# Will this change to a Trainium2 kernel pass its check?

The kernel runs 3 model parts in a row (internlm, longf, tinymoe) on the 8 cores of one Trainium2 chip. It is written with Tile and Bass and kept as a source tree under src/, which a build step joins into one file. The check builds it, runs it in the instruction-level simulator with the race detector on, and compares the outputs with a reference. The source before the change passes.

## The change

~~~diff
--- a/src/common/softmax.py
+++ b/src/common/softmax.py
@@ -1,8 +1,13 @@
 from src.common.matmul import accumulate
 from src.common.types import ACT, ALU, X
 SECOND = 10
+POOLED = (0, 3)
 def ring(k, name, u, n):
     return getattr(k.t, name if u < SECOND else name + "2")[:, u % 2, 0:n]
+def counted(u):
+    return sum((v in POOLED) == (u in POOLED) for v in range(u + 1))
+def weighed(k, engine, u):
+    engine.wait_ge(k.s.nw if u in POOLED else k.s.nm, counted(u))
 def scores_pe(k, u, s, parts, masks, free):
     pe = k.nc.tensor
     for sem, value in free:
@@ -17,22 +22,25 @@
 def exp_act(k, u, s, n):
     act = k.nc.scalar
     if u >= 2:
-        act.wait_ge(k.s.nm, u - 1)
+        weighed(k, act, u - 2)
     act.wait_ge(k.s.mx, u + 1)
     act.activation(ring(k, "p", u, n), s[:, 0:n], ACT.Exp, bias=k.t.stat[:, u, 0:1], accum_out=k.t.stat[:, u, 1:2]).then_inc(k.s.ex, 1)
-def weigh_dve(k, u, n):
-    dve = k.nc.vector
-    dve.wait_ge(k.s.ex, u + 1)
-    dve.reciprocal(k.t.stat[:, u, 2:3], k.t.stat[:, u, 1:2]).then_inc(k.s.rc, 1)
+def reciprocal_dve(k, u):
+    k.nc.vector.wait_ge(k.s.ex, u + 1)
+    k.nc.vector.reciprocal(k.t.stat[:, u, 2:3], k.t.stat[:, u, 1:2]).then_inc(k.s.rc, 1)
+def weigh(k, u, n):
+    engine, nm = (k.nc.gpsimd, k.s.nw) if u in POOLED else (k.nc.vector, k.s.nm)
+    if u not in POOLED:
+        reciprocal_dve(k, u)
     if u >= 2:
-        dve.wait_ge(k.s.pt, u - 1)
-    dve.wait_ge(k.s.rc, u + 1)
-    dve.tensor_scalar(ring(k, "pn", u, n), ring(k, "p", u, n), k.t.stat[:, u, 2:3], None, ALU.mult).then_inc(k.s.nm, 1)
+        engine.wait_ge(k.s.pt, u - 1)
+    engine.wait_ge(k.s.rc, u + 1)
+    engine.tensor_scalar(ring(k, "pn", u, n), ring(k, "p", u, n), k.t.stat[:, u, 2:3], None, ALU.mult).then_inc(nm, 1)
 def turn_pe(k, u, n, bank, free):
     pe = k.nc.tensor
     for sem, value in free:
         pe.wait_ge(sem, value)
-    pe.wait_ge(k.s.nm, u + 1)
+    weighed(k, pe, u)
     for lo in range(0, n, 128):
         last = pe.transpose(bank[:, lo : lo + 128], ring(k, "pn", u, n)[:, lo : lo + 128], k.t.ident)
     last.then_inc(k.s.pt, 1)
--- a/src/internlm/attend.py
+++ b/src/internlm/attend.py
@@ -28,8 +28,8 @@
 def exp_act(k, u):
     both(k.nc.scalar, u, k.s.mx)
     softmax.exp_act(k, u, where(k, u)[3], where(k, u)[2])
-def weigh_dve(k, u):
-    softmax.weigh_dve(k, u, where(k, u)[2])
+def weigh(k, u):
+    softmax.weigh(k, u, where(k, u)[2])
 def turn_pe(k, u):
     free = [(k.s.ex, 9)] if u == 9 else [(k.s.te, u), (k.s.ke, 2 if u < GROUP else 3)]
     softmax.turn_pe(k, u, where(k, u)[2], where(k, u)[4], free)
--- a/src/internlm/plan.py
+++ b/src/internlm/plan.py
@@ -14,7 +14,7 @@
     "x": (A, (128, 5, 2048), BF), "wq": (A + 20480, (128, 16, 256), BF), "wk": (A + 28672, (128, 16, 128), BF), "wv": (A + 32768, (128, 16, 128), BF),
     "wo": (W, (128, 16, 512), BF), "mixT": (W + 16384, (128, 2, 8, 2, 128), BF), "mixT0": (W + 24576, (128, 8, 2, 64), BF),
 }
-LOCAL = "idl con sq tx xe acc rp ra ve kt ke sc mx ex rc nm pt te pv me ob yb0 oo ys nt nv".split()
+LOCAL = "idl con sq tx xe acc rp ra ve kt ke sc mx ex rc nm nw pt te pv me ob yb0 oo ys nt nv".split()
 REMOTE = ["x1r0", "x1t0", "x1t1", "y0r"]
 SENT = ["x1s", "x1s0", "y0s"]
 def rows_of_x(k, i):
--- a/src/longf/attend.py
+++ b/src/longf/attend.py
@@ -21,8 +21,8 @@
     softmax.max_dve(k, u, scores_bank(k, u), where(u)[2])
 def exp_act(k, u):
     softmax.exp_act(k, u, scores_bank(k, u), where(u)[2])
-def weigh_dve(k, u):
-    softmax.weigh_dve(k, u, where(u)[2])
+def weigh(k, u):
+    softmax.weigh(k, u, where(u)[2])
 def turn_pe(k, u):
     softmax.turn_pe(k, u, where(u)[2], k.bank16[4 - 2 * (u % 2)], [(k.s.te, u - 1)])
 def turned_act(k, u):
--- a/src/order/attention.py
+++ b/src/order/attention.py
@@ -1,4 +1,4 @@
-from src.common import consts, warm
+from src.common import consts, softmax, warm
 from src.common.routes import IDS, rank
 from src.internlm import attend, gather, heads, norm, output, plan, project, turn
 from src.internlm.config import MATES
@@ -46,69 +46,70 @@
     attend.scores_pe(k, 0)
     attend.scores_pe(k, 1)
     project.pe(k, 2, 12, 16)
-    project.pe(k, 3, 0, 6)
+    project.pe(k, 3, 0, 4)
     attend.turn_pe(k, 0)
-    project.pe(k, 3, 6, 8)
+    project.pe(k, 3, 4, 6)
     attend.turn_pe(k, 1)
     attend.mix_pe(k, 0)
-    project.pe(k, 3, 8, 9)
+    project.pe(k, 3, 6, 9)
     heads.pe(k, 2)
     attend.mix_pe(k, 1)
     project.pe(k, 3, 9, 12)
     attend.scores_pe(k, 2)
     attend.scores_pe(k, 3)
     project.pe(k, 3, 12, 16)
+    attend.turn_pe(k, 2)
     turn.pe(k, 4)
-    attend.turn_pe(k, 2)
-    project.pe(k, 4, 0, 2)
     attend.turn_pe(k, 3)
     attend.mix_pe(k, 2)
     heads.pe(k, 3)
-    project.pe(k, 4, 2, 6)
     attend.mix_pe(k, 3)
     attend.scores_pe(k, 4)
     attend.scores_pe(k, 5)
-    project.pe(k, 4, 6, 11)
+    project.pe(k, 4, 0, 5)
+    attend.turn_pe(k, 4)
+    project.pe(k, 4, 5, 7)
+    attend.turn_pe(k, 5)
+    attend.mix_pe(k, 4)
+    project.pe(k, 4, 7, 8)
+    attend.mix_pe(k, 5)
     attend.scores_pe(k, 6)
     attend.scores_pe(k, 7)
-    attend.turn_pe(k, 4)
-    project.pe(k, 4, 11, 14)
-    attend.turn_pe(k, 5)
-    attend.mix_pe(k, 4)
-    project.pe(k, 4, 14, 16)
-    attend.mix_pe(k, 5)
+    project.pe(k, 4, 8, 16)
     by_half(k, k.nc.tensor, first_pe, second_pe)
 def first_pe(k):
     s = k.s
-    for b in range(2):
-        output.next_pe(k, 0, b, (s.ex, 6))
-    for u in (6, 7):
-        attend.turn_pe(k, u)
-        attend.mix_pe(k, u)
+    output.next_pe(k, 0, 0, (s.ex, 6))
+    attend.turn_pe(k, 6)
+    output.next_pe(k, 0, 1, (s.ex, 6))
+    attend.turn_pe(k, 7)
     heads.pe(k, 4)
+    attend.mix_pe(k, 6)
+    attend.mix_pe(k, 7)
     attend.scores_pe(k, 8)
     attend.scores_pe(k, 9)
     for b in range(2):
         output.next_pe(k, 1, b, (s.yb0, b + 1))
     attend.turn_pe(k, 8)
+    attend.turn_pe(k, 9)
     attend.mix_pe(k, 8)
-    attend.turn_pe(k, 9)
+    attend.mix_pe(k, 9)
     lproject.pe(k, 0, 0, (s.yb0, 4))
-    attend.mix_pe(k, 9)
     lproject.pe(k, 1, 1, (s.ex, 10))
 def second_pe(k):
     s = k.s
-    for u in (6, 7):
-        attend.turn_pe(k, u)
-        attend.mix_pe(k, u)
+    attend.turn_pe(k, 6)
+    attend.turn_pe(k, 7)
+    attend.mix_pe(k, 6)
+    attend.mix_pe(k, 7)
     heads.pe(k, 4)
     attend.scores_pe(k, 8)
     attend.scores_pe(k, 9)
     output.next_pe(k, 0, 0, (s.ex, 6))
     attend.turn_pe(k, 8)
+    attend.turn_pe(k, 9)
+    output.next_pe(k, 0, 1, (s.ex, 6))
     attend.mix_pe(k, 8)
-    output.next_pe(k, 0, 1, (s.ex, 6))
-    attend.turn_pe(k, 9)
     attend.mix_pe(k, 9)
     lproject.pe(k, 0, 1, (s.yb0, 2))
     output.next_pe(k, 1, 0, (s.ld, 1))
@@ -128,26 +129,26 @@
     attend.exp_act(k, 0)
     attend.exp_act(k, 1)
     norm.last_act(k)
+    attend.turned_act(k, 0)
     project.value_act(k, 2)
-    attend.turned_act(k, 0)
     attend.turned_act(k, 1)
     heads.act(k, 2)
     attend.exp_act(k, 2)
     attend.exp_act(k, 3)
+    attend.turned_act(k, 2)
     project.value_act(k, 3)
-    attend.turned_act(k, 2)
     attend.turned_act(k, 3)
     heads.act(k, 3)
     attend.exp_act(k, 4)
     attend.exp_act(k, 5)
     attend.turned_act(k, 4)
+    attend.turned_act(k, 5)
     attend.exp_act(k, 6)
     attend.exp_act(k, 7)
-    attend.turned_act(k, 5)
+    project.value_act(k, 4)
     attend.turned_act(k, 6)
     attend.turned_act(k, 7)
     heads.act(k, 4)
-    project.value_act(k, 4)
     attend.exp_act(k, 8)
     attend.exp_act(k, 9)
     attend.turned_act(k, 8)
@@ -171,31 +172,31 @@
     turn.dve(k, 3, 1)
     attend.max_dve(k, 0)
     attend.max_dve(k, 1)
+    softmax.reciprocal_dve(k, 0)
     project.products_dve(k, 2)
-    attend.weigh_dve(k, 0)
-    attend.weigh_dve(k, 1)
+    attend.weigh(k, 1)
     attend.mixed_dve(k, 0)
     attend.mixed_dve(k, 1)
     attend.max_dve(k, 2)
     attend.max_dve(k, 3)
+    attend.weigh(k, 2)
+    softmax.reciprocal_dve(k, 3)
     project.products_dve(k, 3)
     project.sums(k, 3, 1, k.nc.vector)
-    attend.weigh_dve(k, 2)
     turn.dve(k, 4, 0)
-    attend.weigh_dve(k, 3)
-    turn.dve(k, 4, 1)
     attend.mixed_dve(k, 2)
     attend.mixed_dve(k, 3)
     attend.max_dve(k, 4)
     attend.max_dve(k, 5)
-    attend.weigh_dve(k, 4)
+    attend.weigh(k, 4)
+    attend.weigh(k, 5)
+    turn.dve(k, 4, 1)
+    attend.mixed_dve(k, 4)
+    attend.mixed_dve(k, 5)
     attend.max_dve(k, 6)
     attend.max_dve(k, 7)
-    attend.weigh_dve(k, 5)
-    attend.mixed_dve(k, 4)
-    attend.weigh_dve(k, 6)
-    attend.weigh_dve(k, 7)
-    attend.mixed_dve(k, 5)
+    attend.weigh(k, 6)
+    attend.weigh(k, 7)
     project.products_dve(k, 4)
     project.sums(k, 4, 1, k.nc.vector)
     by_half(k, k.nc.vector, first_dve, second_dve)
@@ -207,9 +208,9 @@
     attend.max_dve(k, 8)
     attend.max_dve(k, 9)
     output.next_dve(k, 1, 0)
-    attend.weigh_dve(k, 8)
+    attend.weigh(k, 8)
     output.next_dve(k, 1, 1)
-    attend.weigh_dve(k, 9)
+    attend.weigh(k, 9)
     attend.mixed_dve(k, 8)
     lproject.dve(k, 0, 0)
     attend.mixed_dve(k, 9)
@@ -220,9 +221,9 @@
     attend.mixed_dve(k, 7)
     attend.max_dve(k, 8)
     attend.max_dve(k, 9)
-    attend.weigh_dve(k, 8)
+    attend.weigh(k, 8)
     output.next_dve(k, 0, 0)
-    attend.weigh_dve(k, 9)
+    attend.weigh(k, 9)
     attend.mixed_dve(k, 8)
     output.next_dve(k, 0, 1)
     attend.mixed_dve(k, 9)
@@ -233,11 +234,15 @@
     lproject.dve(k, 1, 0)
 def pool(k):
     consts.pool(k)
-    for i in range(3):
+    for i in range(2):
         for half in range(2):
             project.sums(k, i, half, k.nc.gpsimd)
     for arm in k.nc.gpsimd.switch_core_id(n=IDS):
+        attend.weigh(k, 0)
+        for half in range(2):
+            project.sums(k, 2, half, k.nc.gpsimd)
         gather.tile(k, arm, 1)
+        attend.weigh(k, 3)
         project.sums(k, 3, 0, k.nc.gpsimd)
         gather.tile(k, arm, 2)
         gather.tile(k, arm, 3)
--- a/src/order/longf.py
+++ b/src/order/longf.py
@@ -39,7 +39,7 @@
         (attend.exp_act if step == "x" else attend.turned_act)(k, u)
 def dve(k):
     gates.dve(k)
-    steps = {"m": attend.max_dve, "w": attend.weigh_dve, "o": attend.mixed_dve}
+    steps = {"m": attend.max_dve, "w": attend.weigh, "o": attend.mixed_dve}
     for step, u in zip("mmwmwowoommwmwowoo", (10, 11, 10, 12, 11, 10, 12, 11, 12, 13, 14, 13, 15, 14, 13, 15, 14, 15)):
         steps[step](k, u)
 def pool(k):
~~~

## Review

The change moves two softmax scalings to the Pool engine with a second semaphore and reorders several engine streams. This look asks what lines 1 to 80 of the order file hold before the change.

~~~text
$ cat -n src/order/attention.py | sed -n '1,80p'
1	from src.common import consts, warm
2	from src.common.routes import IDS, rank
3	from src.internlm import attend, gather, heads, norm, output, plan, project, turn
4	from src.internlm.config import MATES
5	from src.longf import handover
6	from src.longf import plan as lplan
7	from src.longf import project as lproject
8	from src.tinymoe import gates
9	from src.tinymoe import plan as mplan
10	def by_half(k, engine, first, second):
11	    for arm in engine.switch_core_id(n=IDS):
12	        (first if rank(arm) < MATES else second)(k)
13	def sp(k):
14	    plan.load(k)
15	    k.here = k.nc.sync.partition_id() == 0
16	    plan.load_more(k)
17	    plan.load_output(k)
18	    plan.load_rest(k)
19	    heads_left = lplan.heads(k)
20	    for n in range(6):
21	        mplan.load_parts(k, 0, n, n + 1)
22	        for part in heads_left[3 * n // 2 : 3 * (n + 1) // 2]:
23	            k.stream.start(*part)
24	    mplan.load_small(k)
25	    lplan.load_small(k)
26	    k.stream.window = 2
27	def pe(k):
28	    warm.ones_pe(k, 8, 6)
29	    turn.pe(k, 0)
30	    warm.ones_pe(k, 14, 6)
31	    project.pe(k, 0, 0, 8, ("wk", "wv"))
32	    warm.ones_pe(k, 3, 6)
33	    turn.pe(k, 1)
34	    warm.ones_pe(k, 4, 6)
35	    project.pe(k, 0, 8, 16, ("wk", "wv"))
36	    project.pe(k, 1, 0, 16, ("wk", "wv"))
37	    project.pe(k, 0, 0, 16, ("wq",))
38	    turn.pe(k, 2)
39	    project.pe(k, 1, 0, 16, ("wq",))
40	    project.pe(k, 2, 0, 8)
41	    heads.pe(k, 0)
42	    turn.pe(k, 3)
43	    project.pe(k, 2, 8, 9)
44	    heads.pe(k, 1)
45	    project.pe(k, 2, 9, 12)
46	    attend.scores_pe(k, 0)
47	    attend.scores_pe(k, 1)
48	    project.pe(k, 2, 12, 16)
49	    project.pe(k, 3, 0, 6)
50	    attend.turn_pe(k, 0)
51	    project.pe(k, 3, 6, 8)
52	    attend.turn_pe(k, 1)
53	    attend.mix_pe(k, 0)
54	    project.pe(k, 3, 8, 9)
55	    heads.pe(k, 2)
56	    attend.mix_pe(k, 1)
57	    project.pe(k, 3, 9, 12)
58	    attend.scores_pe(k, 2)
59	    attend.scores_pe(k, 3)
60	    project.pe(k, 3, 12, 16)
61	    turn.pe(k, 4)
62	    attend.turn_pe(k, 2)
63	    project.pe(k, 4, 0, 2)
64	    attend.turn_pe(k, 3)
65	    attend.mix_pe(k, 2)
66	    heads.pe(k, 3)
67	    project.pe(k, 4, 2, 6)
68	    attend.mix_pe(k, 3)
69	    attend.scores_pe(k, 4)
70	    attend.scores_pe(k, 5)
71	    project.pe(k, 4, 6, 11)
72	    attend.scores_pe(k, 6)
73	    attend.scores_pe(k, 7)
74	    attend.turn_pe(k, 4)
75	    project.pe(k, 4, 11, 14)
76	    attend.turn_pe(k, 5)
77	    attend.mix_pe(k, 4)
78	    project.pe(k, 4, 14, 16)
79	    attend.mix_pe(k, 5)
80	    by_half(k, k.nc.tensor, first_pe, second_pe)
~~~

The previous lines gave the Tensor order up to line 80. This look asks how the Vector and Pool streams stand from line 160 on.

~~~text
$ cat -n src/order/attention.py | sed -n '160,239p'
160	    lproject.act(k, 0, 1)
161	    lproject.act(k, 1, 0)
162	def dve(k):
163	    for i in range(2):
164	        for b in range(2):
165	            turn.dve(k, i, b)
166	    project.products_dve(k, 0)
167	    turn.dve(k, 2, 0)
168	    turn.dve(k, 2, 1)
169	    project.products_dve(k, 1)
170	    turn.dve(k, 3, 0)
171	    turn.dve(k, 3, 1)
172	    attend.max_dve(k, 0)
173	    attend.max_dve(k, 1)
174	    project.products_dve(k, 2)
175	    attend.weigh_dve(k, 0)
176	    attend.weigh_dve(k, 1)
177	    attend.mixed_dve(k, 0)
178	    attend.mixed_dve(k, 1)
179	    attend.max_dve(k, 2)
180	    attend.max_dve(k, 3)
181	    project.products_dve(k, 3)
182	    project.sums(k, 3, 1, k.nc.vector)
183	    attend.weigh_dve(k, 2)
184	    turn.dve(k, 4, 0)
185	    attend.weigh_dve(k, 3)
186	    turn.dve(k, 4, 1)
187	    attend.mixed_dve(k, 2)
188	    attend.mixed_dve(k, 3)
189	    attend.max_dve(k, 4)
190	    attend.max_dve(k, 5)
191	    attend.weigh_dve(k, 4)
192	    attend.max_dve(k, 6)
193	    attend.max_dve(k, 7)
194	    attend.weigh_dve(k, 5)
195	    attend.mixed_dve(k, 4)
196	    attend.weigh_dve(k, 6)
197	    attend.weigh_dve(k, 7)
198	    attend.mixed_dve(k, 5)
199	    project.products_dve(k, 4)
200	    project.sums(k, 4, 1, k.nc.vector)
201	    by_half(k, k.nc.vector, first_dve, second_dve)
202	def first_dve(k):
203	    output.next_dve(k, 0, 0)
204	    output.next_dve(k, 0, 1)
205	    attend.mixed_dve(k, 6)
206	    attend.mixed_dve(k, 7)
207	    attend.max_dve(k, 8)
208	    attend.max_dve(k, 9)
209	    output.next_dve(k, 1, 0)
210	    attend.weigh_dve(k, 8)
211	    output.next_dve(k, 1, 1)
212	    attend.weigh_dve(k, 9)
213	    attend.mixed_dve(k, 8)
214	    lproject.dve(k, 0, 0)
215	    attend.mixed_dve(k, 9)
216	    gates.diagonal_dve(k)
217	    lproject.dve(k, 1, 1)
218	def second_dve(k):
219	    attend.mixed_dve(k, 6)
220	    attend.mixed_dve(k, 7)
221	    attend.max_dve(k, 8)
222	    attend.max_dve(k, 9)
223	    attend.weigh_dve(k, 8)
224	    output.next_dve(k, 0, 0)
225	    attend.weigh_dve(k, 9)
226	    attend.mixed_dve(k, 8)
227	    output.next_dve(k, 0, 1)
228	    attend.mixed_dve(k, 9)
229	    lproject.dve(k, 0, 1)
230	    gates.diagonal_dve(k)
231	    output.next_dve(k, 1, 0)
232	    output.next_dve(k, 1, 1)
233	    lproject.dve(k, 1, 0)
234	def pool(k):
235	    consts.pool(k)
236	    for i in range(3):
237	        for half in range(2):
238	            project.sums(k, i, half, k.nc.gpsimd)
239	    for arm in k.nc.gpsimd.switch_core_id(n=IDS):
~~~

This look asks how attend.py assigns banks and waits to each unit u of the internlm attention.

~~~text
$ cat -n src/internlm/attend.py | sed -n '1,80p'
1	from src.common import softmax
2	from src.internlm.config import FIRST, GROUP, ORDER, TILES
3	def where(k, u):
4	    i, g = ORDER[u // GROUP], u % GROUP
5	    if i == 0:
6	        return i, g, 128, k.bank[0][:, 128 * g : 128 * g + 128], k.bank16[4]
7	    if i < TILES - 1:
8	        return i, g, 128 * (i + 1), k.bank[5 + g], k.bank16[4]
9	    two = k.every[:, 0:2] if g == 0 else k.every[:, 2:4]
10	    return i, g, 640, two.rearrange("p b n -> p (b n)"), k.bank16[1 if g else 4]
11	def both(engine, u, sem):
12	    if ORDER[u // GROUP] == 0:
13	        engine.wait_ge(sem, (u | 1) + 1)
14	def scores_pe(k, u):
15	    i, g, n, s, _ = where(k, u)
16	    free = [] if g else [(k.s.ke, i + 1)]
17	    if i == 0:
18	        free += [(k.s.xe, 2 * TILES)]
19	    elif i < TILES - 1:
20	        free += [(k.s.ex, u - 1)] if u >= GROUP else []
21	    else:
22	        free += [(k.s.ve, TILES)] if g else [(k.s.ex, u)]
23	    q, keys = k.t.qkT[:, g, 128 * i : 128 * i + 128], k.t.qkT[:, 2]
24	    softmax.scores_pe(k, u, s, [(q, keys[:, lo : min(lo + 512, n)], lo) for lo in range(0, n, 512)], [(k.t.causal, n - 128)], free)
25	def max_dve(k, u):
26	    both(k.nc.vector, u, k.s.sc)
27	    softmax.max_dve(k, u, where(k, u)[3], where(k, u)[2])
28	def exp_act(k, u):
29	    both(k.nc.scalar, u, k.s.mx)
30	    softmax.exp_act(k, u, where(k, u)[3], where(k, u)[2])
31	def weigh_dve(k, u):
32	    softmax.weigh_dve(k, u, where(k, u)[2])
33	def turn_pe(k, u):
34	    free = [(k.s.ex, 9)] if u == 9 else [(k.s.te, u), (k.s.ke, 2 if u < GROUP else 3)]
35	    softmax.turn_pe(k, u, where(k, u)[2], where(k, u)[4], free)
36	def turned_act(k, u):
37	    softmax.turned(k, u, where(k, u)[2], where(k, u)[4], k.nc.scalar)
38	def mix_pe(k, u):
39	    i = ORDER[u // GROUP]
40	    free = [(k.s.ve, i + 1), *([(k.s.me, u)] if u else [])]
41	    softmax.mix_pe(k, u, k.bank[7][:, 0:128], [k.t.v[:, j] for j in range(i + 1)], free)
42	def mixed_dve(k, u):
43	    i, g = ORDER[u // GROUP], u % GROUP
44	    mix, mine = k.bank[7][:, 0:128], k.t.mine[:, i]
45	    if i == 0:
46	        softmax.mixed(k, u, mix.rearrange("e (d t) -> e d t", t=FIRST), mine.rearrange("e (d h t) -> e h d t", h=GROUP, t=FIRST)[:, g], k.nc.vector)
47	    else:
48	        softmax.mixed(k, u, mix, mine[:, 128 * g : 128 * g + 128], k.nc.vector)
~~~

The unit functions of attend.py call softmax.py. This look asks which waits the common softmax functions hold before the change.

~~~text
$ cat -n src/common/softmax.py | sed -n '1,70p'
1	from src.common.matmul import accumulate
2	from src.common.types import ACT, ALU, X
3	SECOND = 10
4	def ring(k, name, u, n):
5	    return getattr(k.t, name if u < SECOND else name + "2")[:, u % 2, 0:n]
6	def scores_pe(k, u, s, parts, masks, free):
7	    pe = k.nc.tensor
8	    for sem, value in free:
9	        pe.wait_ge(sem, value)
10	    todo = [(a, b, lo, True) for a, b, lo in parts] + [(k.t.ident, m, lo, False) for m, lo in masks]
11	    for n, (a, b, lo, new) in enumerate(todo):
12	        last = pe.matmul(s[:, lo : lo + b.shape[-1]], a, b, start=new, stop=n == len(todo) - 1, skip_group_check=True)
13	    last.then_inc(k.s.sc, 1)
14	def max_dve(k, u, s, n):
15	    k.nc.vector.wait_ge(k.s.sc, u + 1)
16	    k.nc.vector.tensor_reduce(k.t.stat[:, u, 0:1], s[:, 0:n], X, ALU.max, negate=True).then_inc(k.s.mx, 1)
17	def exp_act(k, u, s, n):
18	    act = k.nc.scalar
19	    if u >= 2:
20	        act.wait_ge(k.s.nm, u - 1)
21	    act.wait_ge(k.s.mx, u + 1)
22	    act.activation(ring(k, "p", u, n), s[:, 0:n], ACT.Exp, bias=k.t.stat[:, u, 0:1], accum_out=k.t.stat[:, u, 1:2]).then_inc(k.s.ex, 1)
23	def weigh_dve(k, u, n):
24	    dve = k.nc.vector
25	    dve.wait_ge(k.s.ex, u + 1)
26	    dve.reciprocal(k.t.stat[:, u, 2:3], k.t.stat[:, u, 1:2]).then_inc(k.s.rc, 1)
27	    if u >= 2:
28	        dve.wait_ge(k.s.pt, u - 1)
29	    dve.wait_ge(k.s.rc, u + 1)
30	    dve.tensor_scalar(ring(k, "pn", u, n), ring(k, "p", u, n), k.t.stat[:, u, 2:3], None, ALU.mult).then_inc(k.s.nm, 1)
31	def turn_pe(k, u, n, bank, free):
32	    pe = k.nc.tensor
33	    for sem, value in free:
34	        pe.wait_ge(sem, value)
35	    pe.wait_ge(k.s.nm, u + 1)
36	    for lo in range(0, n, 128):
37	        last = pe.transpose(bank[:, lo : lo + 128], ring(k, "pn", u, n)[:, lo : lo + 128], k.t.ident)
38	    last.then_inc(k.s.pt, 1)
39	def turned(k, u, n, bank, engine):
40	    if u >= 2:
41	        engine.wait_ge(k.s.pv, u - 1)
42	    engine.wait_ge(k.s.pt, u + 1)
43	    copy = engine.tensor_copy if engine is k.nc.vector else engine.copy
44	    copy(ring(k, "pT", u, n), bank[:, 0:n]).then_inc(k.s.te, 1)
45	def mix_pe(k, u, mix, values, free):
46	    pe = k.nc.tensor
47	    for sem, value in free:
48	        pe.wait_ge(sem, value)
49	    pe.wait_ge(k.s.te, u + 1)
50	    weights = ring(k, "pT", u, 128 * len(values))
51	    accumulate(pe, mix, ((v, weights[:, 128 * j : 128 * j + 128]) for j, v in enumerate(values))).then_inc(k.s.pv, 1)
52	def mixed(k, u, mix, dst, engine):
53	    engine.wait_ge(k.s.pv, u + 1)
54	    copy = engine.tensor_copy if engine is k.nc.vector else engine.copy
55	    copy(dst, mix).then_inc(k.s.me, 1)
~~~

The projections carry many waits that the reordering touches. This look asks how project.py sets sums, products_dve, value_act and pe with their semaphores.

~~~text
$ cat -n src/internlm/project.py | sed -n '1,80p'
1	from src.common.types import ACT, ALU
2	from src.internlm.config import CHUNKS
3	from src.internlm.norm import there
4	COLUMNS = {"wk": (256, 384), "wv": (384, 512), "wq": (0, 256)}
5	ALL = ("wk", "wv", "wq")
6	def pe(k, i, lo, hi, parts=ALL):
7	    pe, t, acc = k.nc.tensor, k.t, k.bank[2 + i % 2]
8	    if lo == 0 and i >= 2:
9	        pe.wait_ge(k.s.rp, i - 1)
10	        pe.wait_ge(k.s.ve, i - 1)
11	    for c in range(lo, hi):
12	        if c % 8 == 0:
13	            pe.wait_ge(k.s.xe, 2 * i + c // 8 + 1)
14	            for w in parts if i == 0 else ():
15	                k.stream.wait_part(pe, w, c // 8)
16	        for w in parts:
17	            a, b = COLUMNS[w]
18	            last = pe.matmul(acc[:, a:b], t.hT[:, i % 2, c], getattr(t, w)[:, c], start=c == 0 and w == "wk", stop=c == CHUNKS - 1, skip_group_check=True)
19	    if hi == CHUNKS and "wq" in parts:
20	        last.then_inc(k.s.acc, 1)
21	def products_dve(k, i):
22	    dve, t = k.nc.vector, k.t
23	    if i == 0:
24	        k.stream.wait(dve, "turn")
25	    if i >= 2:
26	        dve.wait_ge(k.s.ra, 2 * (i - 1))
27	    dve.wait_ge(k.s.sq, there(i))
28	    dve.wait_ge(k.s.acc, i + 1)
29	    heads = k.bank[2 + i % 2][:, 0:384].rearrange("t (h e) -> t h e", h=3)
30	    lo, hi = heads[:, :, 0:64], heads[:, :, 64:128]
31	    cos, sin = (t.cs[:, n, i].unsqueeze(1).to_broadcast([128, 3, 64]) for n in range(2))
32	    for n, (part, turn) in enumerate(((lo, cos), (hi, sin), (hi, cos), (lo, sin))):
33	        last = dve.scalar_tensor_tensor(t.rot[:, i % 2, n], part, t.rms[:, i : i + 1], turn, ALU.mult, ALU.mult)
34	    last.then_inc(k.s.rp, 1)
35	def sums(k, i, half, engine):
36	    if i >= 2:
37	        engine.wait_ge(k.s.kt, i - 1)
38	    engine.wait_ge(k.s.rp, i + 1)
39	    rot, qk = k.t.rot[:, i % 2], k.t.qk[:, i % 2]
40	    engine.tensor_tensor(qk[:, :, 64 * half : 64 * half + 64], rot[:, 2 * half], rot[:, 2 * half + 1], ALU.add if half else ALU.subtract).then_inc(k.s.ra, 1)
41	def value_act(k, i):
42	    a, t = k.nc.scalar, k.t
43	    a.wait_ge(k.s.sq, there(i))
44	    a.wait_ge(k.s.rp, i + 1)
45	    a.activation(t.v[:, i], k.bank[2 + i % 2][:, 384:512], ACT.Copy, scale=t.rms[:, i : i + 1]).then_inc(k.s.ve, 1)
~~~

These lines gave the waits: scores_pe of tile 0 waits xe at twice TILES (attend.py 18), and the change puts turn.dve(4, 1) behind max_dve 4 and 5. Open hazards: that wait as a cycle, heads.pe(4) ahead of mix_pe, other readers of nm, the ra counts, gather ahead of Pool scaling. What are ORDER, TILES, GROUP?

~~~text
$ grep -rnE '\b(ORDER|TILES|GROUP|FIRST|MATES|CHUNKS)\b *(,.*)?=' src
src/tinymoe/config.py:3:CHUNKS = 12
src/internlm/config.py:2:TILES = 5
src/internlm/config.py:3:CHUNKS = 16
src/internlm/config.py:4:GROUP = 2
src/internlm/config.py:7:ORDER = (1, 2, 3, 0, 4)
src/internlm/config.py:8:MATES, OWN = 4, 2
src/internlm/config.py:9:FIRST = 64
src/internlm/output.py:40:        pe.matmul(y[:, b], block(t.xo0, b), t.ident[0:FIRST, 0:FIRST], start=b == 0, stop=False, skip_group_check=True)
src/internlm/attend.py:46:        softmax.mixed(k, u, mix.rearrange("e (d t) -> e d t", t=FIRST), mine.rearrange("e (d h t) -> e h d t", h=GROUP, t=FIRST)[:, g], k.nc.vector)
src/internlm/gather.py:11:    send_all(g, arm, {peer: [(to, t.mine[:, i], 0)] for peer in order(me) if peer // MATES == die}, getattr(s, f"x1t{j}"), s.x1s)
src/longf/config.py:2:CHUNKS = 6
src/longf/config.py:4:MATES = 4
~~~

ORDER is (1, 2, 3, 0, 4) at config.py 7, so units 4 and 5 are tile 3. This look asks which bank heads.pe writes and which waits guard it against transposes and copies.

~~~text
$ cat -n src/internlm/heads.py | sed -n '1,60p'
1	from src.common.types import ACT
2	from src.internlm.config import SCALE, TILES
3	def turned(k, i):
4	    return k.bank16[4 if i < 3 else 1][:, 0:384].rearrange("e (h t) -> e h t", h=3)
5	def pe(k, i):
6	    pe, t = k.nc.tensor, k.t
7	    if i == 2:
8	        pe.wait_ge(k.s.te, 2)
9	    if i == 3:
10	        pe.wait_ge(k.s.xe, 2 * TILES)
11	    if i >= 1:
12	        pe.wait_ge(k.s.ke, i)
13	    pe.wait_ge(k.s.ra, 2 * (i + 1))
14	    for h in range(3):
15	        last = pe.transpose(turned(k, i)[:, h], t.qk[:, i % 2, h], t.ident)
16	    last.then_inc(k.s.kt, 1)
17	def act(k, i):
18	    a, t = k.nc.scalar, k.t
19	    a.wait_ge(k.s.kt, i + 1)
20	    rows = turned(k, i)
21	    a.activation(t.qkT[:, 0:2, 128 * i : 128 * i + 128], rows[:, 0:2], ACT.Copy, scale=SCALE)
22	    a.copy(t.qkT[:, 2, 128 * i : 128 * i + 128], rows[:, 2]).then_inc(k.s.ke, 1)
~~~

heads.py 9-10 makes heads.pe(3) wait for xe at twice TILES. This look asks which banks turn.pe writes and what turn.dve waits for and increments.

~~~text
$ cat -n src/internlm/turn.py | sed -n '1,60p'
1	from src.common.types import ALU
2	from src.internlm.config import CHUNKS
3	def pe(k, i):
4	    pe, t = k.nc.tensor, k.t
5	    if i == 0:
6	        pe.wait_ge(k.s.idl, 16)
7	    k.stream.wait(pe, f"x{i}")
8	    chunks = t.x[:, i].rearrange("t (p c) -> t c p", c=CHUNKS)
9	    for b in range(2):
10	        if i >= 1:
11	            pe.wait_ge(k.s.xe, 2 * (i - 1) + b + 1)
12	        for c in range(8):
13	            last = pe.transpose(k.bank16[b][:, 128 * c : 128 * c + 128], chunks[:, 8 * b + c], t.ident)
14	        last.then_inc(k.s.tx, 1)
15	def dve(k, i, b):
16	    dve, t = k.nc.vector, k.t
17	    if i == 0 and b == 0:
18	        k.stream.wait(dve, "gain")
19	    if i >= 2:
20	        dve.wait_ge(k.s.acc, i - 1)
21	    dve.wait_ge(k.s.tx, 2 * i + b + 1)
22	    gain = t.gain[:, 8 * b : 8 * b + 8].unsqueeze(2).to_broadcast([128, 8, 128])
23	    dve.tensor_tensor(t.hT[:, i % 2, 8 * b : 8 * b + 8], k.bank16[b].rearrange("p (c t) -> p c t", c=8), gain, ALU.mult).then_inc(k.s.xe, 1)
~~~

This look asks what gather.tile waits for on the Pool engine, since weigh of unit 3 now stands behind gather.tile(1).

~~~text
$ cat -n src/internlm/gather.py | sed -n '1,70p'
1	from src.common.exchange import send_all
2	from src.common.routes import NEAR, order, rank
3	from src.internlm.config import FIRST, GROUP, MATES, MIX0_OUT, ORDER, OWN
4	def done(k, i):
5	    k.nc.gpsimd.wait_ge(k.s.me, GROUP * (ORDER.index(i) + 1))
6	def tile(k, arm, i):
7	    g, t, s, me = k.nc.gpsimd, k.t, k.s, rank(arm)
8	    done(k, i)
9	    die, j = divmod(i - 1, OWN)
10	    to = t.mixT[:, j, me].rearrange("e h t -> e (h t)")
11	    send_all(g, arm, {peer: [(to, t.mine[:, i], 0)] for peer in order(me) if peer // MATES == die}, getattr(s, f"x1t{j}"), s.x1s)
12	def first(k, arm):
13	    g, t, s, me = k.nc.gpsimd, k.t, k.s, rank(arm)
14	    done(k, 0)
15	    to, mine = t.mixT0[:, me].rearrange("e h t -> e (h t)"), t.mine[:, 0].rearrange("e (d n) -> e d n", n=GROUP * FIRST)
16	    send_all(g, arm, {peer: [(to, mine[:, peer // MATES], 0)] for peer in order(me)}, s.x1r0, s.x1s0, NEAR, 8)
17	def sent_first(k, engine):
18	    engine.wait_ge(k.s.x1s0, MIX0_OUT)
~~~

This look asks which lines of src/ use the semaphores nm, rc, pt, ra, rp, kt, ke and nw.

~~~text
$ grep -rnE '\bs\.(nm|rc|pt|ra|rp|kt|ke|nw)\b' src
src/internlm/project.py:9:        pe.wait_ge(k.s.rp, i - 1)
src/internlm/project.py:26:        dve.wait_ge(k.s.ra, 2 * (i - 1))
src/internlm/project.py:34:    last.then_inc(k.s.rp, 1)
src/internlm/project.py:37:        engine.wait_ge(k.s.kt, i - 1)
src/internlm/project.py:38:    engine.wait_ge(k.s.rp, i + 1)
src/internlm/project.py:40:    engine.tensor_tensor(qk[:, :, 64 * half : 64 * half + 64], rot[:, 2 * half], rot[:, 2 * half + 1], ALU.add if half else ALU.subtract).then_inc(k.s.ra, 1)
src/internlm/project.py:44:    a.wait_ge(k.s.rp, i + 1)
src/internlm/attend.py:16:    free = [] if g else [(k.s.ke, i + 1)]
src/internlm/attend.py:34:    free = [(k.s.ex, 9)] if u == 9 else [(k.s.te, u), (k.s.ke, 2 if u < GROUP else 3)]
src/internlm/heads.py:12:        pe.wait_ge(k.s.ke, i)
src/internlm/heads.py:13:    pe.wait_ge(k.s.ra, 2 * (i + 1))
src/internlm/heads.py:16:    last.then_inc(k.s.kt, 1)
src/internlm/heads.py:19:    a.wait_ge(k.s.kt, i + 1)
src/internlm/heads.py:22:    a.copy(t.qkT[:, 2, 128 * i : 128 * i + 128], rows[:, 2]).then_inc(k.s.ke, 1)
src/common/softmax.py:20:        act.wait_ge(k.s.nm, u - 1)
src/common/softmax.py:26:    dve.reciprocal(k.t.stat[:, u, 2:3], k.t.stat[:, u, 1:2]).then_inc(k.s.rc, 1)
src/common/softmax.py:28:        dve.wait_ge(k.s.pt, u - 1)
src/common/softmax.py:29:    dve.wait_ge(k.s.rc, u + 1)
src/common/softmax.py:30:    dve.tensor_scalar(ring(k, "pn", u, n), ring(k, "p", u, n), k.t.stat[:, u, 2:3], None, ALU.mult).then_inc(k.s.nm, 1)
src/common/softmax.py:35:    pe.wait_ge(k.s.nm, u + 1)
src/common/softmax.py:38:    last.then_inc(k.s.pt, 1)
src/common/softmax.py:42:    engine.wait_ge(k.s.pt, u + 1)
~~~

heads.pe(3) waits for xe at twice TILES, and the change puts turn.dve(4, 1) behind mixed_dve 2 and 3. Which lines of src/ increment or wait for xe, pv, sc and te?

~~~text
$ grep -rnE '\.(xe|pv|sc|te)\b' src
src/tinymoe/plan.py:25:    units = [(s.pv, UNITS)]
src/internlm/turn.py:11:            pe.wait_ge(k.s.xe, 2 * (i - 1) + b + 1)
src/internlm/turn.py:23:    dve.tensor_tensor(t.hT[:, i % 2, 8 * b : 8 * b + 8], k.bank16[b].rearrange("p (c t) -> p c t", c=8), gain, ALU.mult).then_inc(k.s.xe, 1)
src/internlm/output.py:21:    pe.wait_ge(k.s.te, UNITS)
src/internlm/project.py:13:            pe.wait_ge(k.s.xe, 2 * i + c // 8 + 1)
src/internlm/attend.py:18:        free += [(k.s.xe, 2 * TILES)]
src/internlm/attend.py:26:    both(k.nc.vector, u, k.s.sc)
src/internlm/attend.py:34:    free = [(k.s.ex, 9)] if u == 9 else [(k.s.te, u), (k.s.ke, 2 if u < GROUP else 3)]
src/internlm/heads.py:8:        pe.wait_ge(k.s.te, 2)
src/internlm/heads.py:10:        pe.wait_ge(k.s.xe, 2 * TILES)
src/common/softmax.py:13:    last.then_inc(k.s.sc, 1)
src/common/softmax.py:15:    k.nc.vector.wait_ge(k.s.sc, u + 1)
src/common/softmax.py:41:        engine.wait_ge(k.s.pv, u - 1)
src/common/softmax.py:44:    copy(ring(k, "pT", u, n), bank[:, 0:n]).then_inc(k.s.te, 1)
src/common/softmax.py:49:    pe.wait_ge(k.s.te, u + 1)
src/common/softmax.py:51:    accumulate(pe, mix, ((v, weights[:, 128 * j : 128 * j + 128]) for j, v in enumerate(values))).then_inc(k.s.pv, 1)
src/common/softmax.py:53:    engine.wait_ge(k.s.pv, u + 1)
src/longf/mlp.py:9:    pe.wait_ge(s.te, FIRST_UNIT + UNITS)
src/longf/attend.py:27:    softmax.turn_pe(k, u, where(u)[2], k.bank16[4 - 2 * (u % 2)], [(k.s.te, u - 1)])
~~~

The xe grep shows one increment, turn.py 23. A cycle now stands: heads.pe(3), turn.dve(4, 1), mixed_dve(3). It rests on heads.py 9-10, turn.py 23, softmax.py 53 and the diff. Does the check stop with the Tensor engine at heads.pe(3) waiting for the tenth xe?

## Verdict

1. The change moves the scaling of units 0 and 3 to Pool with semaphore nw and reorders the streams.
2. New counts: counted(u) gives nw 1 for unit 0 and 2 for unit 3, nm 1 for unit 1 and 2 for unit 2. The grep shows nm used in softmax.py alone. Reciprocals stay in unit order on Vector, so rc holds. The p and pn rings keep their nm or nw and pt waits.
3. Pool: weigh(3) follows gather.tile(1), which waits for me 2 (gather.py 5); mixed_dve 0 and 1 precede unit 3 on Vector. No cycle there.
4. The ra count: sums(3, 1) follows mixed_dve(1), hence mix_pe(1), which follows heads.pe(2) and its wait for ra 6. Ordered.
5. Bank 4: heads.pe(4) takes bank 1 (heads.py 4). Its reuse against units 8 and 9 was not worked through and lies after step 8.
6. Deciding wait: heads.pe(3) waits for xe 2 * TILES = 2 * 5 = 10 (heads.py 9-10, config.py 2). The only increment of xe is turn.py 23; the tenth is turn.dve(4, 1).
7. Before, Vector ran turn.dve(4, 1) at line 186, ahead of mixed_dve 2 and 3.
8. Now it follows mixed_dve(3), max_dve(4) and weigh(5). mixed_dve(3) waits for pv 4 (softmax.py 53), given by mix_pe(3), which stands behind heads.pe(3) on Tensor. Tensor and Vector wait on each other for ever.

Forecast: deadlock.

## The check

~~~text
tile_stack_internlm_longf_tinymoe.py: 44 modules, 1793 lines
E   concourse.bass_interp.DeadlockException: Deadlock detected!
Core 7 deadlocked waiting for Sem146 (xe), sem=9 is_ge 10 in I-11620
Core 7 deadlocked waiting for Sem162 (me), sem=3 is_ge 4 in I-4626:  PL RemoteDMAHostgenTriggerAnt wait:S[me]>=4 out=[dt.bfloat16@timed_kernel/mixT_134_set+233216:[[4096, 4], [1, 256]], dt.bfloat16@timed_kernel/mixT_134_set+249600:[[4096, 4], [1, 256]], dt.bfloat16@timed_kernel/mixT_134_set+3840:[[4096, 4], [1, 256]], dt.bfloat16@timed_kernel/mixT_134_set+20224:[[4096, 4], [1, 256]], dt.bfloat16@timed_kernel/mixT_134_set+36608:[[4096, 4], [1, 256]], dt.bfloat16@timed_kernel/
Core 7 deadlocked waiting for Sem151 (kt), sem=3 is_ge 4 in I-40475
Core 7 deadlocked waiting for Sem161 (pv), sem=3 is_ge 4 in I-41502
Core 7 deadlocked waiting for Sem147 (acc), sem=4 is_ge 5 in I-47775
(cores stuck: [0, 1, 2, 3, 4, 5, 6, 7]; every core's waits and its program are in check.log)
1 failed
~~~

## Finding the cause

The run stopped with xe at 9 of 10, kt at 3 of 4, pv at 3 of 4 and me at 3 of 4 on core 7. This look asks which cores check.log names with those waits.

~~~text
$ grep -rnE 'Core 0 deadlocked|Core 7 deadlocked|Race|I-11620\b|I-41502\b|I-40475\b|I-47775\b' check.log
18: Core 7 deadlocked waiting for Sem146 (xe), sem=9 is_ge 10 in instruction I-11620
19: Core 7 deadlocked waiting for Sem162 (me), sem=3 is_ge 4 in instruction I-4626
20: Core 7 deadlocked waiting for Sem151 (kt), sem=3 is_ge 4 in instruction I-40475
21: Core 7 deadlocked waiting for Sem161 (pv), sem=3 is_ge 4 in instruction I-41502
22: Core 7 deadlocked waiting for Sem147 (acc), sem=4 is_ge 5 in instruction I-47775
3347: I-4990:  PL RemoteDMAHostgenTriggerAnt wait:S[me]>=4 out=[dt.bfloat16@timed_kernel/mixT_134_set+68096:[[4096, 4], [1, 256]], dt.bfloat16@timed_kernel/mixT_134_set+100864:[[4096, 4], [1, 256]], dt.bfloat16@timed_kernel/mixT_134_set+133632:[[4096, 4], [1, 256]], dt.bfloat16@timed_kernel/mixT_134_set+166400:[[4096, 
3348: Core 0 deadlocked waiting for Sem146 (xe), sem=9 is_ge 10 in instruction I-11620
3349: Core 0 deadlocked waiting for Sem162 (me), sem=3 is_ge 4 in instruction I-4782
3350: Core 0 deadlocked waiting for Sem151 (kt), sem=3 is_ge 4 in instruction I-40475
3351: Core 0 deadlocked waiting for Sem161 (pv), sem=3 is_ge 4 in instruction I-41502
3352: Core 0 deadlocked waiting for Sem147 (acc), sem=4 is_ge 5 in instruction I-47775
5021: Core 6 deadlocked waiting for Sem146 (xe), sem=9 is_ge 10 in instruction I-11620
5023: Core 6 deadlocked waiting for Sem151 (kt), sem=3 is_ge 4 in instruction I-40475
5024: Core 6 deadlocked waiting for Sem161 (pv), sem=3 is_ge 4 in instruction I-41502
5025: Core 6 deadlocked waiting for Sem147 (acc), sem=4 is_ge 5 in instruction I-47775
7197: Core 2 deadlocked waiting for Sem146 (xe), sem=9 is_ge 10 in instruction I-11620
7199: Core 2 deadlocked waiting for Sem151 (kt), sem=3 is_ge 4 in instruction I-40475
7200: Core 2 deadlocked waiting for Sem161 (pv), sem=3 is_ge 4 in instruction I-41502
7201: Core 2 deadlocked waiting for Sem147 (acc), sem=4 is_ge 5 in instruction I-47775
11569: Core 5 deadlocked waiting for Sem146 (xe), sem=9 is_ge 10 in instruction I-11620
11571: Core 5 deadlocked waiting for Sem151 (kt), sem=3 is_ge 4 in instruction I-40475
11572: Core 5 deadlocked waiting for Sem161 (pv), sem=3 is_ge 4 in instruction I-41502
11573: Core 5 deadlocked waiting for Sem147 (acc), sem=4 is_ge 5 in instruction I-47775
11636: Core 1 deadlocked waiting for Sem146 (xe), sem=9 is_ge 10 in instruction I-11620
11638: Core 1 deadlocked waiting for Sem151 (kt), sem=3 is_ge 4 in instruction I-40475
11639: Core 1 deadlocked waiting for Sem161 (pv), sem=3 is_ge 4 in instruction I-41502
11640: Core 1 deadlocked waiting for Sem147 (acc), sem=4 is_ge 5 in instruction I-47775
15402: Core 4 deadlocked waiting for Sem146 (xe), sem=9 is_ge 10 in instruction I-11620
15404: Core 4 deadlocked waiting for Sem151 (kt), sem=3 is_ge 4 in instruction I-40475
15405: Core 4 deadlocked waiting for Sem161 (pv), sem=3 is_ge 4 in instruction I-41502
15406: Core 4 deadlocked waiting for Sem147 (acc), sem=4 is_ge 5 in instruction I-47775
[cut]
~~~

This look asks where dve of the changed file holds turn.dve(4, 0) and turn.dve(4, 1).

~~~text
$ cat -n src/order/attention.py | sed -n '162,216p'
162	    lproject.act(k, 1, 0)
163	def dve(k):
164	    for i in range(2):
165	        for b in range(2):
166	            turn.dve(k, i, b)
167	    project.products_dve(k, 0)
168	    turn.dve(k, 2, 0)
169	    turn.dve(k, 2, 1)
170	    project.products_dve(k, 1)
171	    turn.dve(k, 3, 0)
172	    turn.dve(k, 3, 1)
173	    attend.max_dve(k, 0)
174	    attend.max_dve(k, 1)
175	    softmax.reciprocal_dve(k, 0)
176	    project.products_dve(k, 2)
177	    attend.weigh(k, 1)
178	    attend.mixed_dve(k, 0)
179	    attend.mixed_dve(k, 1)
180	    attend.max_dve(k, 2)
181	    attend.max_dve(k, 3)
182	    attend.weigh(k, 2)
183	    softmax.reciprocal_dve(k, 3)
184	    project.products_dve(k, 3)
185	    project.sums(k, 3, 1, k.nc.vector)
186	    turn.dve(k, 4, 0)
187	    attend.mixed_dve(k, 2)
188	    attend.mixed_dve(k, 3)
189	    attend.max_dve(k, 4)
190	    attend.max_dve(k, 5)
191	    attend.weigh(k, 4)
192	    attend.weigh(k, 5)
193	    turn.dve(k, 4, 1)
194	    attend.mixed_dve(k, 4)
195	    attend.mixed_dve(k, 5)
196	    attend.max_dve(k, 6)
197	    attend.max_dve(k, 7)
198	    attend.weigh(k, 6)
199	    attend.weigh(k, 7)
200	    project.products_dve(k, 4)
201	    project.sums(k, 4, 1, k.nc.vector)
202	    by_half(k, k.nc.vector, first_dve, second_dve)
203	def first_dve(k):
204	    output.next_dve(k, 0, 0)
205	    output.next_dve(k, 0, 1)
206	    attend.mixed_dve(k, 6)
207	    attend.mixed_dve(k, 7)
208	    attend.max_dve(k, 8)
209	    attend.max_dve(k, 9)
210	    output.next_dve(k, 1, 0)
211	    attend.weigh(k, 8)
212	    output.next_dve(k, 1, 1)
213	    attend.weigh(k, 9)
214	    attend.mixed_dve(k, 8)
215	    lproject.dve(k, 0, 0)
216	    attend.mixed_dve(k, 9)
~~~

This look asks which banks and waits output.next_pe uses, since its place among turn_pe and mix_pe also changed and comes after the stall.

~~~text
$ cat -n src/internlm/output.py | sed -n '1,60p'
1	from src.common.matmul import accumulate
2	from src.internlm.config import BLOCKS, CHUNKS, FIRST, MIX0_IN, MIX_IN, OWN, UNITS, block
3	def next_bank(k, b):
4	    return k.bank[5 + b][:, 0:128]
5	def next_pe(k, j, b, free):
6	    pe, t, s = k.nc.tensor, k.t, k.s
7	    if j == b == 0:
8	        k.stream.wait(pe, "xo", "wo_next", "wo_rest")
9	    pe.wait_ge(*free)
10	    pe.matmul(next_bank(k, b), block(t.xo[:, j], b), t.ident, start=True, stop=False, skip_group_check=True)
11	    if b == 0:
12	        pe.wait_ge(getattr(s, f"x1t{j}"), MIX_IN)
13	    accumulate(pe, next_bank(k, b), ((block(t.wo[:, c], b), t.mixT[:, j, c // 2, c % 2]) for c in range(CHUNKS)), new=False).then_inc(s.ob, 1)
14	def next_dve(k, j, b):
15	    k.nc.vector.wait_ge(k.s.ob, 2 * j + b + 1)
16	    k.nc.vector.tensor_copy(k.t.yT[:, j, b], next_bank(k, b)).then_inc(k.s.yb0, 1)
17	def rest_block(k, b):
18	    return k.bank[1][:, 256 * (b - 2) : 256 * (b - 1)]
19	def rest_begin_pe(k):
20	    pe, t = k.nc.tensor, k.t
21	    pe.wait_ge(k.s.te, UNITS)
22	    for b in (2, 3):
23	        for j in range(OWN):
24	            out = rest_block(k, b)[:, 128 * j : 128 * j + 128]
25	            pe.matmul(out, block(t.xo[:, j], b), t.ident, start=b == 2 and j == 0, stop=False, skip_group_check=True)
26	def rest_pe(k, b, first, end):
27	    t = k.t
28	    pairs = ((block(t.wo[:, c], b), t.mixT[:, :, c // 2, c % 2]) for c in range(first, end))
29	    last = accumulate(k.nc.tensor, rest_block(k, b), pairs, new=False, done=end == CHUNKS)
30	    if b == BLOCKS - 1 and end == CHUNKS:
31	        last.then_inc(k.s.oo, 1)
32	def first_blocks(k):
33	    return k.bank[1][:, 0 : FIRST * BLOCKS].rearrange("p (b t) -> p b t", t=FIRST)
34	def first_pe(k, lo, hi):
35	    pe, t, s, y = k.nc.tensor, k.t, k.s, first_blocks(k)
36	    if lo == 0:
37	        pe.wait_ge(s.ys, 1)
38	        pe.wait_ge(s.x1r0, MIX0_IN)
39	    for b in range(lo, hi):
40	        pe.matmul(y[:, b], block(t.xo0, b), t.ident[0:FIRST, 0:FIRST], start=b == 0, stop=False, skip_group_check=True)
41	        last = accumulate(pe, y[:, b], ((block(t.wo[:, c], b), t.mixT0[:, c // 2, c % 2]) for c in range(CHUNKS)), new=False)
42	    if hi == BLOCKS:
43	        last.then_inc(s.oo, 1)
44	def rest_dve(k):
45	    k.nc.vector.wait_ge(k.s.oo, 1)
46	    k.nc.vector.tensor_copy(k.t.yT[:, :, 2:4], k.bank[1].rearrange("p (b j t) -> p j b t", b=2, j=OWN)).then_inc(k.s.ys, 1)
47	def first_dve(k):
48	    k.nc.vector.wait_ge(k.s.oo, 2)
49	    k.nc.vector.tensor_copy(k.t.yT0, first_blocks(k)).then_inc(k.s.ys, 1)
~~~

This look asks which banks and waits lproject.pe uses, since mix_pe of unit 9 now precedes it in first_pe.

~~~text
$ cat -n src/longf/project.py | sed -n '1,60p'
1	from src.common.matmul import accumulate
2	from src.common.types import ACT, ALU
3	from src.longf.config import B_3, B_K, B_Q, B_V, CHUNKS, PARTS, SCALE, X_IN
4	KBANK, QBANK = (5, 2), (6, 3)
5	def join_pool(k):
6	    g, t = k.nc.gpsimd, k.t
7	    k.stream.wait(g, "heads_w_q", "heads_w_k")
8	    for n, w in enumerate((t.wq2, t.wk2)):
9	        g.tensor_copy(t.w3[:, :, 64 * n : 64 * n + 64], w[:, :, 128:192]).then_inc(k.s.wj, 1)
10	def pe(k, n, l, free):
11	    pe, t, s = k.nc.tensor, k.t, k.s
12	    if n == 0:
13	        k.stream.wait(pe, "heads_w_k", "heads_w_q", "heads_w_v", "biases")
14	        pe.wait_ge(s.wj, 2)
15	    pe.wait_ge(*free)
16	    ones, row = t.ones[64:65, :], lambda at, lo, hi: t.rows[64:65, at + lo : at + hi]
17	    kacc, qacc = k.bank[KBANK[n]], k.bank[QBANK[n]]
18	    biases = [(kacc[:, 0:128], row(B_K, 0, 128), ones), (kacc[:, 128:256], row(B_3, 0, 128), ones), (qacc[:, 0:128], row(B_Q, 0, 128), ones), (qacc[:, 128:320], ones, row(B_V, 0, 192))]
19	    for j, (out, left, right) in enumerate(biases):
20	        pe.matmul(out, left, right, start=j % 2 == 0, stop=False, skip_group_check=True)
21	    x = [t.lx[:, l, c] for c in range(CHUNKS)]
22	    for b, chunks in enumerate(PARTS):
23	        pe.wait_ge(getattr(s, f"x2r{l}{b}"), X_IN)
24	        for c in chunks:
25	            ends = c == CHUNKS - 1
26	            pe.matmul(kacc[:, 0:128], t.wk2[:, c, 0:128], x[c], start=False, stop=ends, skip_group_check=True)
27	            last = pe.matmul(kacc[:, 128:256], t.w3[:, c], x[c], start=False, stop=ends, skip_group_check=True)
28	    last.then_inc(s.lk, 1)
29	    accumulate(pe, qacc[:, 0:128], ((t.wq2[:, c, 0:128], x[c]) for c in range(CHUNKS)), new=False)
30	    accumulate(pe, qacc[:, 128:320], ((x[c], t.wv2[:, c]) for c in range(CHUNKS)), new=False).then_inc(s.lq, 1)
31	def dve(k, n, l):
32	    dve, t, acc = k.nc.vector, k.t, k.bank[KBANK[n]]
33	    here = slice(128 * l, 128 * l + 128)
34	    dve.wait_ge(k.s.lk, n + 1)
35	    dve.tensor_copy(t.kk[:, 0, here], acc[:, 0:128])
36	    dve.tensor_copy(t.kk[0:64, 1, here], acc[64:128, 128:256])
37	    dve.tensor_scalar(t.q[0:64, 1, here], acc[0:64, 128:256], SCALE, None, ALU.mult).then_inc(k.s.ld, 1)
38	def act(k, n, l):
39	    a, t, acc = k.nc.scalar, k.t, k.bank[QBANK[n]]
40	    a.wait_ge(k.s.lq, n + 1)
41	    a.activation(t.q[:, 0, 128 * l : 128 * l + 128], acc[:, 0:128], ACT.Copy, scale=SCALE)
42	    a.copy(t.vv[:, l], acc[:, 128:320]).then_inc(k.s.la, 1)
~~~

The check names all eight cores as stuck, and the seven whose log lines are printed (all but core 3) show the same xe, kt, pv and acc counts; output.py 3-4 puts next_pe on banks 5 and 6, and lproject.pe uses banks 5, 2, 6 and 3. Does moving turn.dve(4, 1) ahead of mixed_dve(2) let the changed kernel pass?

The message shows xe at 9 where 10 is wanted, pv and kt at 3 where 4 is wanted. heads.pe(3) waits for xe 10 (heads.py 9-10), because it writes bank 1, which turn.dve(4, 1) reads. The tenth xe increment is turn.dve(4, 1) (turn.py 23). The change moved that step on Vector from before mixed_dve(2) to line 193, behind mixed_dve(3) at line 188. mixed_dve(3) waits for pv 4 from mix_pe(3) (softmax.py 53 and 51), which stands behind heads.pe(3) on Tensor. So Tensor waits for Vector and Vector for Tensor. kt 4 would come from heads.pe(3), acc 5 from project.pe on tile 4, and the Pool send waits for me 4 from mixed_dve(3). Line 193 set it off.

~~~diff
--- a/src/order/attention.py
+++ b/src/order/attention.py
@@ -184,13 +184,13 @@
     project.products_dve(k, 3)
     project.sums(k, 3, 1, k.nc.vector)
     turn.dve(k, 4, 0)
+    turn.dve(k, 4, 1)
     attend.mixed_dve(k, 2)
     attend.mixed_dve(k, 3)
     attend.max_dve(k, 4)
     attend.max_dve(k, 5)
     attend.weigh(k, 4)
     attend.weigh(k, 5)
-    turn.dve(k, 4, 1)
     attend.mixed_dve(k, 4)
     attend.mixed_dve(k, 5)
     attend.max_dve(k, 6)
~~~

The check likely passes: turn.dve(4, 1) needs tx 10 from turn.pe(4), which stands before heads.pe(3) on Tensor, so xe reaches 10 and the cycle is gone. The waits for units 4 to 9 likely close no other cycle; the Pool scaling keeps its counts.

~~~text
tile_stack_internlm_longf_tinymoe.py: 44 modules, 1793 lines
Relative error of output 0 in the simulator: 3.439e-03
Relative error of output 1 in the simulator: 5.690e-03
Relative error of output 2 in the simulator: 6.905e-03
1 passed
~~~

The fix was run again with one part left out at a time (lines of the changed kernel):
- src/order/attention.py:187: needed; without it: E   concourse.bass_interp.DeadlockException: Deadlock detected!
- src/order/attention.py:193: needed; without it: E   AssertionError: relative error 1.344714e-01 > 2e-2 in output 0

## Why

In src/order/attention.py the change moved turn.dve(4, 1) on the Vector engine from before mixed_dve(2) to behind mixed_dve(3). heads.pe(3) waits for xe 10 (heads.py 9-10), and the tenth increment is turn.dve(4, 1) (turn.py 23). mixed_dve(3) waits for pv 4 from mix_pe(3), which stands behind heads.pe(3) on the Tensor engine, so the two engines waited on each other. The failed run shows xe at 9 of 10 and pv at 3 of 4 on core 7. Moving that one line ahead of mixed_dve(2), with the Pool scaling of units 0 and 3 kept, made the check pass.

In these runs, the order with turn.dve(4, 1) behind mixed_dve(3) deadlocked, while the source before the change and the version that passed both have it ahead of mixed_dve(2).

Read before the verdict: src/order/attention.py:1-80, src/order/attention.py:160-239, src/internlm/attend.py:1-80, src/common/softmax.py:1-70, src/internlm/project.py:1-80, src/internlm/heads.py:1-60, src/internlm/turn.py:1-60, src/internlm/gather.py:1-70.
